# Will this change to a Trainium2 kernel pass its check?

The kernel runs 3 model parts in a row (starcoder3, gmlpb, pe) on the 8 cores of one Trainium2 chip. It is written with Tile and Bass and kept as a source tree under src/, which a build step joins into one file. The check builds it, runs it in the instruction-level simulator with the race detector on, and compares the outputs with a reference. The source before the change passes.

## The change

~~~diff
--- a/src/common/fold.py
+++ b/src/common/fold.py
@@ -20,17 +20,4 @@
     for i in tiles:
         last = pe.e.matmul(o, lhsT=window(s, i, rows), rhs=got[:, i], start=False, stop=i == tiles[-1])
     return b, o, pe.mark(last)
-def fold_halves(s, got, tiles, n, arrived, ring, bias):
-    pe, rows = s.pe, 16 * len(tiles)
-    ones, row, ready = bias
-    b, ps = ring.take(pe)
-    pe.wait(ready)
-    for h in range(2):
-        pe.e.matmul(ps[64 * h : 64 * h + rows, :n], lhsT=ones[:, :rows], rhs=row[:, h * n : (h + 1) * n], start=True, stop=False)
-    pe.wait(*arrived)
-    for i in tiles:
-        for h in range(2):
-            o = ps[64 * h : 64 * h + rows, :n]
-            last = pe.e.matmul(o, lhsT=window(s, i, rows), rhs=got[:, i, h * n : (h + 1) * n], start=False, stop=i == tiles[-1])
-    return b, ps, pe.mark(last)
 
--- a/src/common/norm.py
+++ b/src/common/norm.py
@@ -1,16 +1,5 @@
 from src.common.kit import I32, ALU, AX, EPS
 SEED, C0, C1 = float(0x5F1FFFF9), 1.68191391, 0.703952253
-def rsqrt(s, v, y, t, ready=()):
-    d = s.dve
-    d.wait(*ready)
-    chain = lambda ins: d.wait(d.mark(ins))
-    chain(d.e.tensor_scalar(v, v, 0.0, EPS, ALU.max, ALU.add))
-    chain(d.e.tensor_scalar(t.bitcast(I32), v.bitcast(I32), 1, None, ALU.logical_shift_right))
-    chain(d.e.tensor_scalar(y.bitcast(I32), t.bitcast(I32), -1.0, SEED, ALU.mult, ALU.add))
-    for c0, c1 in ((C0, C1), (1.5, 0.5)):
-        chain(d.e.tensor_tensor(t, y, v, ALU.mult))
-        chain(d.e.scalar_tensor_tensor(t, t, -c1, y, ALU.mult, ALU.mult))
-        chain(d.e.scalar_tensor_tensor(y, t, c0, y, ALU.add, ALU.mult))
 def root(s, v, y, ready):
     s.dve.wait(ready)
     s.pool.wait(s.dve.mark(s.dve.e.tensor_scalar(v, v, EPS, None, ALU.add)), s.m["half"])
@@ -43,8 +32,8 @@
     d.wait(d.mark(d.e.tensor_scalar(tot, tot, 1.0 / width, None, ALU.mult)))
     var, y, t = (small[:, i, :n] for i in range(3))
     d.wait(d.mark(d.e.tensor_tensor(t, tot[:, :, 0], tot[:, :, 0], ALU.mult)))
-    m = d.mark(d.e.tensor_tensor(var, tot[:, :, 1], t, ALU.subtract))
-    rsqrt(s, var, y, t, [m])
+    d.wait(d.mark(d.e.tensor_tensor(var, tot[:, :, 1], t, ALU.subtract)))
+    d.wait(root(s, var, y, d.mark(d.e.tensor_scalar(var, var, 0.0, None, ALU.max))))
 def spread(s, vals, hilo, rows, out, rings):
     dve, pe, act, tiles = s.dve, s.pe, s.act, vals.shape[1]
     dve.wait(dve.mark(dve.e.tensor_copy(hilo[:, :, :, 0], vals)))
--- a/src/gmlp/enter.py
+++ b/src/gmlp/enter.py
@@ -3,12 +3,15 @@
 from src.common.kit import ALU, ACT
 from src.common.vectors import col
 from src.gmlp.config import N, P
+def stats_in(s, x, ready):
+    s.dve.wait(ready)
+    s.m["xstats"] = s.dve.mark(s.dve.e.bn_stats(s.gsm[:P, 0:6], x[:P, :]))
+    return s.m["xstats"]
 def norm_in(s, b, x, ready):
     dve, sm = s.dve, s.gsm
-    dve.wait(*ready)
-    dve.wait(dve.mark(dve.e.bn_stats(sm[:P, 0:6], x)))
+    dve.wait(s.m["xstats"])
     var = dve.mark(dve.e.bn_aggr(sm[:P, 6:8], sm[:P, 0:6]))
-    dve.wait(norm.root(s, sm[:P, 7:8], sm[:P, 8:9], var))
+    dve.wait(norm.root(s, sm[:P, 7:8], sm[:P, 8:9], var), *ready)
     s.m["gxn"] = dve.mark(dve.e.tensor_scalar(s.gxn, x, sm[:P, 6:7], sm[:P, 8:9], ALU.subtract, ALU.mult))
 def turn(s, b, ring):
     pe, marks = s.pe, []
--- a/src/gmlp/order.py
+++ b/src/gmlp/order.py
@@ -6,6 +6,8 @@
     ring, big = s.banks.ring(1, 2), s.banks.ring(3, 4, 0)
     x, ready = s.y0[:64, :512], list(s.m["y0", 0])
     for b in (0, 1):
+        if b:
+            enter.stats_in(s, x, ready)
         enter.norm_in(s, b, x, ready)
         fill(s, 9)
         if b:
@@ -27,7 +29,6 @@
         if b == 0:
             s.sp.wait(s.m["gate"])
             plan.load_win(s, 1, 0, (2,))
-            eplan.load_bias(s)
             down.load(s, 3)
             down.settle(s)
             down.send(s, 0, 4, 1, after=s.m["gate"])
--- a/src/pe/enter.py
+++ b/src/pe/enter.py
@@ -8,17 +8,19 @@
     s.pool.wait(s.m["all1", 0], s.m["block1_over"])
     s.m["exown"] = s.pool.mark(s.pool.e.tensor_copy(s.exown, from_))
 def normalise(s, rings):
-    dve, pe, act = s.dve, s.pe, s.act
+    dve, pe, act, roots = s.dve, s.pe, s.act, []
     dve.wait(s.m["all1", 0], s.m["block1_over"])
+    banks = [r.take(pe) for r in rings]
+    def stats(t):
+        dve.wait(dve.mark(dve.e.bn_stats(s.eln[:, t, 0:6], s.all1[:, t])))
+        var = dve.mark(dve.e.bn_aggr(s.eln[:, t, 6:8], s.eln[:, t, 0:6]))
+        roots.append(norm.root(s, s.eln[:, t, 7:8], s.esmall[:, 0, t : t + 1], var))
+    stats(0)
     for t in range(TILES):
-        last = dve.e.bn_stats(s.eln[:, t, 0:6], s.all1[:, t])
-    dve.wait(dve.mark(last))
-    for t in range(TILES):
-        last = dve.e.bn_aggr(s.eln[:, t, 6:8], s.eln[:, t, 0:6])
-    norm.rsqrt(s, s.eln[:, :, 7], s.esmall[:, 0], s.esmall[:, 1], [dve.mark(last)])
-    banks = [r.take(pe) for r in rings]
-    for t in range(TILES):
+        if t + 1 < TILES:
+            stats(t + 1)
         slot, xn = s.exn.take(dve)
+        dve.wait(roots[t])
         mark = dve.mark(dve.e.tensor_scalar(xn, s.all1[:, t], s.eln[:, t, 6:7], s.esmall[:, 0, t : t + 1], ALU.subtract, ALU.mult))
         pe.wait(mark)
         for k in range(4):
--- a/src/pe/mlp.py
+++ b/src/pe/mlp.py
@@ -1,4 +1,4 @@
-from src.common.fold import fold_halves
+from src.common.fold import window
 from src.common.kit import ALU, ACT
 from src.pe.config import T, TILES
 def up(s, ring):
@@ -14,20 +14,31 @@
     for m, (b, ps, done) in enumerate(blocks):
         i, tmp = s.etmp.take(dve)
         dve.wait(done)
-        x = dve.mark(dve.e.tensor_tensor(tmp[:, 0], ps, rstd, ALU.mult))
+        for c in [slice(128 * t, 128 * t + 128) for t in range(TILES)] if m == 3 else [slice(0, T)]:
+            x = dve.mark(dve.e.tensor_tensor(tmp[:, 0, c], ps[:, c], rstd[:, c], ALU.mult))
+            dve.wait(x)
+            last = dve.mark(dve.e.scalar_tensor_tensor(tmp[:, 1, c], shift[:, c], s.egw[:, m, 0:1], tmp[:, 0, c], ALU.mult, ALU.add))
+            act.wait(last)
+            mark = act.mark(act.e.activation(s.ehid[:, m, c], tmp[:, 1, c], ACT.Gelu_apprx_tanh, bias=s.egw[:, m, 1:2], scale=1.0))
+            s.m["ehid", c.start // 128] = mark
         ring.give(b, x)
-        dve.wait(x)
-        x = dve.mark(dve.e.scalar_tensor_tensor(tmp[:, 1], shift, s.egw[:, m, 0:1], tmp[:, 0], ALU.mult, ALU.add))
-        act.wait(x)
-        mark = act.mark(act.e.activation(s.ehid[:, m], tmp[:, 1], ACT.Gelu_apprx_tanh, bias=s.egw[:, m, 1:2], scale=1.0))
         s.etmp.give(i, mark)
-    s.m["ehid"] = mark
+def scale(s):
+    dve = s.dve
+    dve.wait(s.m["e", "w_down"], s.m["els_m"], s.m["eb_down"])
+    for k in range(4):
+        s.m["e", "w_down"] = dve.mark(dve.e.tensor_tensor(s.ew["w_down"][:, k], s.ew["w_down"][:, k], s.elm, ALU.mult))
+    s.m["ebd"] = dve.mark(dve.e.tensor_tensor(s.ebd, s.ebd, s.elm[:48], ALU.mult))
+def residual(s):
+    x = s.ex2s.rearrange("p R f -> p (R f)")
+    s.dve.wait(s.m["ex2s"], s.m["ebd"])
+    s.m["ex2b"] = s.dve.mark(s.dve.e.tensor_tensor(x, x, s.ebd, ALU.add))
 def down(s, ring):
     pe, marks = s.pe, []
     for j in range(2):
         for t in range(TILES):
             b, ps = ring.take(pe)
-            pe.wait(s.m["e", "w_down"], s.m["ehid"])
+            pe.wait(s.m["e", "w_down"], s.m["ehid", t])
             for k in range(4):
                 last = pe.e.matmul(ps, lhsT=s.ehid[:, k, t * 128 : (t + 1) * 128], rhs=s.ew["w_down"][:, k, j * 512 : (j + 1) * 512], start=k == 0, stop=k == 3)
             done = pe.mark(last)
@@ -38,17 +49,20 @@
             ring.give(b, mark)
             marks.append(mark)
         s.m["egot", j] = s.exchange.scatter(f"edn{j}", s.egot[:, :, j * 512 : (j + 1) * 512], s.epart[:, :, j * 512 : (j + 1) * 512], "R (S p) i f -> S (R p) i f", marks)
-def own(s, ring):
-    dve = s.dve
-    bias = (s.c["ones"][96:97, :48], s.rows_c[96:97, :], s.m["ebd"])
-    b, ps, mark = fold_halves(s, s.egot, range(TILES), 512, [s.m["egot", 0], s.m["egot", 1]], ring, bias)
-    dve.wait(mark, s.m["els_m"], s.m["ex2s"])
-    for j in range(2):
-        js = slice(512 * j, 512 * j + 512)
-        m = dve.mark(dve.e.tensor_tensor(s.y2[:, js], ps[64 * j : 64 * j + 48, :], s.elm[:, js], ALU.mult))
-        dve.wait(m)
-        mark = dve.mark(dve.e.tensor_tensor(s.y2[:, js], s.y2[:, js], s.ex2s.rearrange("p R f -> p (R f)")[:, js], ALU.add))
-        out = s.all2[j][:, :].rearrange("(i s p) f -> s i p f", s=8, p=16)
-        s.m["all2", j] = s.exchange.to_root(f"y2_{j}", lambda rank: [(out[rank], s.y2[:, js])], [mark])
-    ring.give(b, m)
+def seed(s, ring):
+    s.m["y2"] = [ring.take(s.pe) for _ in range(2)]
+    s.pe.wait(s.m["ex2b"], s.m["comb"])
+    for j, (b, ps) in enumerate(s.m["y2"]):
+        s.pe.e.matmul(ps[:48, :], lhsT=s.c["ident"][:48, :48], rhs=s.ex2s.rearrange("p R f -> p (R f)")[:, 512 * j : 512 * j + 512], start=True, stop=False)
+def own(s, j, ring, clock):
+    pe, js = s.pe, slice(512 * j, 512 * j + 512)
+    b, ps = s.m["y2"][j]
+    pe.wait(s.m["egot", j])
+    for t in range(TILES):
+        last = pe.e.matmul(ps[:48, :], lhsT=window(s, t, 48), rhs=s.egot[:, t, js], start=False, stop=t == TILES - 1)
+    clock.wait(pe.mark(last))
+    mark = clock.mark(clock.e.copy(s.y2[:, js], ps[:48, :]) if clock is s.act else clock.e.tensor_copy(s.y2[:, js], ps[:48, :]))
+    ring.give(b, mark)
+    out = s.all2[j][:, :].rearrange("(i s p) f -> s i p f", s=8, p=16)
+    s.m["all2", j] = s.exchange.to_root(f"y2_{j}", lambda rank: [(out[rank], s.y2[:, js])], [mark])
 
--- a/src/pe/order.py
+++ b/src/pe/order.py
@@ -21,6 +21,7 @@
     down.load(s, 5)
     plan.load_scale(s, s.els, "ls_a", None)
     plan.load_scale(s, s.elm, "ls_m", None)
+    plan.load_scale(s, s.ebd, "b_down", None)
     enter.normalise(s, [B(i) for i in (1, 2, 3, 4)])
     fill(s, 5)
     big, small = B(1, 2), B(3, 4)
@@ -53,10 +54,12 @@
     s.preload(ACT.Gelu_apprx_tanh)
     own_ring, out_ring = B(0, 1), B(2, 3)
     fill(s, 12)
+    mlp.scale(s)
     down.settle(s)
     down.send(s, 4)
     out.weight_sums(s, B(4))
     own(3, own_ring)
+    down.send_rows(s, 3, [s.m["emixall"]])
     fill(s, 5)
     warm.keep(s, 3, 4)
     for t in range(3):
@@ -69,14 +72,19 @@
     warm.keep(s, 7, 2)
     out.statistics(s, [B(3), B(4)])
     down.settle(s)
-    down.send_rows(s, 3, [s.m["eh2"]])
+    down.send_rows(s, 4, [s.m["eh2"]])
     down.send(s, 5, after=s.m["eh2"])
     mlp.up(s, B(1, 2, 3, 4))
     out.send_residual(s)
-    warm.keep(s, 6, 0)
+    mlp.residual(s)
+    warm.keep(s, 2, 0)
     mlp.down(s, B(4, 5, 6, 7))
+    y2_ring = B(2, 3)
+    mlp.seed(s, y2_ring)
     own(5, own_ring)
-    warm.keep(s, 6, 3)
-    down.send_rows(s, 4, [s.m["egot", 1]])
-    mlp.own(s, B(1, 2))
+    warm.keep(s, 2, 4)
+    mlp.own(s, 0, y2_ring, s.act)
+    warm.keep(s, 5, 4)
+    down.send_rows(s, 5, [s.m["egot", 1]])
+    mlp.own(s, 1, y2_ring, s.dve)
 
--- a/src/pe/plan.py
+++ b/src/pe/plan.py
@@ -13,7 +13,7 @@
     s.els = c.take("els", [128, 128])
     under = lambda x, name, shape, dtype=F32: region(s, "F", x).take(name, shape, dtype)
     s.etmp = Ring([region(s, "A", 21504 + 3072 * i).take(f"etmp{i}", [128, 2, T], F32) for i in range(2)])
-    s.ehT, s.eh2, s.elm = a.take("ehT", [128, 8, T]), a.take("eh2", [128, 8, T]), a.take("elm", [48, D])
+    s.ehT, s.eh2, s.elm = a.take("ehT", [128, 8, T]), a.take("eh2", [128, 8, T]), a.take("elm", [128, D])
     s.erows = under(f.at_ - f.first, "erows", [2, 2, T], BF)
     s.eq, s.ek, s.evT = (f.take(n, [128, T]) for n in ("eq", "ek", "evT"))
     s.ev = f.take("ev", [128, TILES, 128])
@@ -29,6 +29,7 @@
     assert f.at_ - f.first <= 24 * 1024
     s.ejunk = region(s, "F", 24 * 1024 + 1792).take("ejunk", [128, 128])
     s.epart, s.egot, s.y2 = d.take("epart", [128, TILES, D]), d.take("egot", [128, TILES, D]), d.take("y2", [48, D])
+    s.ebd = region(s, "E", 18432).take("ebd", [48, D])
     s.ebo = region(s, "F", 24 * 1024 + 1536).take("ebo", [1, 128])
     s.all2 = [s.nc.dram_tensor(f"all2_{h}", [T, 512], s.y2.dtype) for h in range(2)]
     s.out1 = s.nc.dram_tensor("out1", [512, 512], s.y2.dtype)
@@ -47,8 +48,6 @@
     st, ins = s.stream, s.ins
     s.m["etab"] = [st.load(r, ins[N + n].rearrange("(p t) w -> p t w", p=128), after) for n, r in zip(("cos", "sin"), s.eraw)]
     s.m["ebo"] = st.load(s.ebo, ins[N + "b_o"].unsqueeze(0))
-def load_bias(s):
-    s.m["ebd"] = s.stream.load(s.rows_c[96:97, :], s.ins[N + "b_down"].unsqueeze(0))
 def load(s, names, after):
     s.sp.wait(*after)
     for n in names:
--- a/src/schedule.py
+++ b/src/schedule.py
@@ -53,7 +53,7 @@
     shown = {"out1": s.out1[:, :]}
     for name, tensors in (("all0", s.all0), ("all2", s.all2)):
         shown |= {(name, i): t[:, :] for i, t in enumerate(tensors)}
-    late = {("all0", 1): s.m["emixall"], ("all0", 2): s.m["eh2"]}
+    late = {("all0", 1): s.m["emixall"], ("all0", 2): s.m["eh2"], ("all0", 3): s.m["eh2"]}
     for key, t in shown.items():
         for count, n in filter(None, (s.m[key], late.get(key))):
             done.setdefault((count.sem, n), []).append(t)
@@ -62,9 +62,9 @@
         done[e.sem, e.n] = []
     done[s.act.sem, s.act.n] = rest + [b[:] for b in s.arena.banks]
 def store(nc, s, outs):
-    for r, (f, n) in enumerate(down.ROWS):
-        nc.sync.dma_start(out=outs[0][:, f * 512 : (f + n) * 512], in_=s.all0[r][:, :])
-        if r == 0:
+    for j in range(6):
+        nc.sync.dma_start(out=outs[0][:, j * 512 : (j + 1) * 512], in_=s.all0[j][:, :])
+        if j == 0:
             nc.sync.dma_start(out=outs[1], in_=s.out1[:, :])
     for h in range(2):
         nc.sync.dma_start(out=outs[2][:, 512 * h : 512 * h + 512], in_=s.all2[h][:, :])
--- a/src/star/down.py
+++ b/src/star/down.py
@@ -3,7 +3,6 @@
 from src.common.plan import region
 from src.star.config import N, CHUNKS, TILES, D
 SLOTS = 3
-ROWS = ((0, 1), (1, 1), (2, 1), (3, 2), (5, 1))
 def place(s):
     b = region(s, "B")
     s.wd = [b.take(f"wd{j}", [128, 6, 512]) for j in range(6)]
@@ -13,7 +12,7 @@
     s.got = [region(s, "G", s.xown_byte + 4096).take("got0", [128, TILES, 512])]
     s.got += [region(s, x, at).take(f"got{j}", [128, TILES, 512]) for j, x, at in ((1, "B", 0), (2, "B", 6144), (3, "D", 24576), (4, "B", 12288), (5, "D", 14336))]
     s.y0 = region(s, "C").take("y0", [80, D])
-    s.all0 = [s.nc.dram_tensor(f"all0_{r}", [640, 512 * n], s.y0.dtype) for r, (_, n) in enumerate(ROWS)]
+    s.all0 = [s.nc.dram_tensor(f"all0_{j}", [640, 512], s.y0.dtype) for j in range(6)]
 def load(s, j, after=()):
     s.m["wd", j] = s.stream.load(s.wd[j], rows(s.ins[N + "w_down"])[:, :, 512 * j : 512 * j + 512], after)
 def load_bias(s):
@@ -55,19 +54,17 @@
     mark = s.exchange.scatter(f"dn{j}_{t0}", s.got[j][:, tiles], s.part[j][:, tiles], "R (S p) i f -> S (R p) i f", [*marks, after])
     s.m.setdefault(("got", j), []).append(mark)
     s.m.setdefault(("part_sent", j), []).append(s.exchange.read)
-def own(s, j, tiles, ring, clock):
+def own(s, j, tiles, ring, clock, stats=None):
     js, first, rows = slice(j * 512, (j + 1) * 512), 16 * tiles[0], 16 * (tiles[-1] + 1)
     res = s.x2s.rearrange("p R f -> p (R f)")[:rows, js]
     b, ps, mark = fold(s, s.got[j], tiles, rows, s.m["got", j], ring, res, s.m["x2s"])
-    clock.wait(mark, *s.m["part_sent", 0])
+    clock.wait(stats(ps, mark) if stats else mark, *s.m["part_sent", 0])
     out, src = s.y0[first:rows, js], ps[first:]
     done = clock.mark(clock.e.copy(out, src) if clock is s.act else clock.e.tensor_copy(out, src))
     ring.give(b, done)
     s.m["folded", j, tiles[0]] = mark
     s.m["y0", j] = [*s.m.get(("y0", j), []), done]
-def send_rows(s, r, after=()):
-    f, w = ROWS[r]
-    out = s.all0[r][:, :].rearrange("(i s p) f -> s i p f", s=8, p=16)
-    ready = [*(m for j in range(f, f + w) for m in s.m["y0", j]), *after]
-    s.m["all0", r] = s.exchange.to_root(f"y0_{r}", lambda rank: [(out[rank], s.y0[:, f * 512 : (f + w) * 512])], ready)
+def send_rows(s, j, after=()):
+    out = s.all0[j][:, :].rearrange("(i s p) f -> s i p f", s=8, p=16)
+    s.m["all0", j] = s.exchange.to_root(f"y0_{j}", lambda rank: [(out[rank], s.y0[:, j * 512 : (j + 1) * 512])], [*s.m["y0", j], *after])
 
--- a/src/star/order.py
+++ b/src/star/order.py
@@ -2,7 +2,7 @@
 from src.common.clock import Count
 from src.common.kit import ACT
 from src.gmlp import plan as gplan
-from src.gmlp import pos
+from src.gmlp import enter, pos
 from src.pe import plan as eplan
 from src.star import attend, down, first, norm2, out, qkv, up
 from src.star.config import N
@@ -177,7 +177,7 @@
     down.load(s, 2)
     gplan.load_wpos1(s)
     gplan.load_bias1(s)
-    down.own(s, 0, range(4), s.down_ring, s.act)
+    down.own(s, 0, range(4), s.down_ring, s.act, lambda ps, mark: enter.stats_in(s, ps, mark))
 def _whole(s, steps):
     for _ in steps:
         pass
~~~

## Review

The diff moves pe biases and row sends. Placement for the last block is in src/pe/plan.py. Where do elm, eh2 and y2 lie, and what is placed in region E up to byte 18432?

~~~text
$ cat -n src/pe/plan.py | sed -n '1,59p'
1	from src.common import softmax
2	from src.common.clock import Ring
3	from src.common.kit import BF, F32, rows
4	from src.common.plan import region
5	from src.pe.config import N, T, D, TILES
6	def place(s):
7	    f, a, c, d, e = region(s, "F"), region(s, "A", 21504), region(s, "C", 6144), region(s, "D"), region(s, "E")
8	    s.ew = {n: e.take("e" + n, [128, k, m]) for n, k, m in (("w_o", 8, 128), ("w_up", 8, 512), ("w_down", 4, D))}
9	    early = region(s, "A", 27648)
10	    s.ew |= {n: early.take("e" + n, [128, 8, 128]) for n in ("w_k", "w_q", "w_v")}
11	    s.all1 = c.take("all1", [128, 4, 512])
12	    s.emixall = c.take("emixall", [128, 8, T])
13	    s.els = c.take("els", [128, 128])
14	    under = lambda x, name, shape, dtype=F32: region(s, "F", x).take(name, shape, dtype)
15	    s.etmp = Ring([region(s, "A", 21504 + 3072 * i).take(f"etmp{i}", [128, 2, T], F32) for i in range(2)])
16	    s.ehT, s.eh2, s.elm = a.take("ehT", [128, 8, T]), a.take("eh2", [128, 8, T]), a.take("elm", [48, D])
17	    s.erows = under(f.at_ - f.first, "erows", [2, 2, T], BF)
18	    s.eq, s.ek, s.evT = (f.take(n, [128, T]) for n in ("eq", "ek", "evT"))
19	    s.ev = f.take("ev", [128, TILES, 128])
20	    s.espread = under(f.at_ - f.first, "espread", [128, 2, T])
21	    s.exn = Ring([f.take(f"exn{i}", [128, 512]) for i in range(3)])
22	    s.epT = Ring([f.take(f"epT{i}", [128, TILES, T]) for i in range(2)])
23	    s.e_soft = softmax.rings(f, "esm", T)
24	    s.ewide = [None, under(f.at_ - f.first, "ewide1", [128, TILES, 128], BF)]
25	    s.ehown, s.emix = f.take("ehown", [128, T]), f.take("emix", [128, T])
26	    s.ex2, s.exown = f.take("ex2", [128, TILES, 128]), f.take("exown", [128, TILES, 128])
27	    s.ehid, s.ex2s = f.take("ehid", [128, 4, T]), f.take("ex2s", [48, 8, 128])
28	    s.ehn = Ring([f.take(f"ehn{i}", [128, 128]) for i in range(2)])
29	    assert f.at_ - f.first <= 24 * 1024
30	    s.ejunk = region(s, "F", 24 * 1024 + 1792).take("ejunk", [128, 128])
31	    s.epart, s.egot, s.y2 = d.take("epart", [128, TILES, D]), d.take("egot", [128, TILES, D]), d.take("y2", [48, D])
32	    s.ebo = region(s, "F", 24 * 1024 + 1536).take("ebo", [1, 128])
33	    s.all2 = [s.nc.dram_tensor(f"all2_{h}", [T, 512], s.y2.dtype) for h in range(2)]
34	    s.out1 = s.nc.dram_tensor("out1", [512, 512], s.y2.dtype)
35	    g = region(s, "G", 2304, 4864)
36	    s.ecos, s.esin = g.take("ecos", [128, T]), g.take("esin", [128, T])
37	    s.eraw = [g.take(f"eraw{i}", [128, TILES, 32]) for i in range(2)]
38	    q = region(s, "G", s.xown_byte, s.xown_byte + 4096)
39	    r = region(s, "G", s.xown_byte + 8192, s.q_byte)
40	    s.ewide[0] = r.take("ewide0", [128, TILES, 128])
41	    s.e_rope = [Ring([x.take(f"erope_{n}{i}", [128, T]) for i in range(2)]) for n, x in zip("sab", (q, q, r))]
42	    s.est, s.egot_st, s.etot = q.take("est", [128, TILES, 2], F32), q.take("egot_st", [128, 8, TILES, 2], F32), q.take("etot", [128, TILES, 2], F32)
43	    s.egb, s.egw, s.evals = q.take("egb", [128, 8, 2]), q.take("egw", [128, 4, 2], F32), q.take("evals", [128, TILES, 2], F32)
44	    s.ehilo = q.take("ehilo", [128, TILES, 2, 2])
45	    s.esmall, s.eln = q.take("esmall", [128, 3, TILES], F32), q.take("eln", [128, TILES, 8], F32)
46	def load_early(s, after):
47	    st, ins = s.stream, s.ins
48	    s.m["etab"] = [st.load(r, ins[N + n].rearrange("(p t) w -> p t w", p=128), after) for n, r in zip(("cos", "sin"), s.eraw)]
49	    s.m["ebo"] = st.load(s.ebo, ins[N + "b_o"].unsqueeze(0))
50	def load_bias(s):
51	    s.m["ebd"] = s.stream.load(s.rows_c[96:97, :], s.ins[N + "b_down"].unsqueeze(0))
52	def load(s, names, after):
53	    s.sp.wait(*after)
54	    for n in names:
55	        s.m["e", n] = s.stream.load(s.ew[n], rows(s.ins[N + n]))
56	def load_scale(s, out, name, after):
57	    s.m["e" + name] = s.stream.load(out, s.ins[N + name].partition_broadcast(out.shape[0]), [after])
58	def store_y1(s):
59	    s.m["out1"] = s.stream.load(s.out1[:, :].rearrange("(i p) f -> p i f", p=128), s.all1, [s.m["all1", 0], s.m["all1", 3]])
~~~

Region E takes w_o, w_up and w_down from byte 0, and ebd goes to byte 18432; elm sits behind eh2 in A and grows to 128 rows. The widths in the take lines put w_down's end at 2048+8192+8192=18432, where ebd begins. Which tiles do src/star and src/gmlp take in A and E, which ebd at 18432 and the wider elm would share?

~~~text
$ grep -rnE 'region\(s, "?[AEx]"?|for .* in .*\("(j|A|E)"|\b[ae]\.take\(' src
src/pe/plan.py:7:    f, a, c, d, e = region(s, "F"), region(s, "A", 21504), region(s, "C", 6144), region(s, "D"), region(s, "E")
src/pe/plan.py:8:    s.ew = {n: e.take("e" + n, [128, k, m]) for n, k, m in (("w_o", 8, 128), ("w_up", 8, 512), ("w_down", 4, D))}
src/pe/plan.py:9:    early = region(s, "A", 27648)
src/pe/plan.py:15:    s.etmp = Ring([region(s, "A", 21504 + 3072 * i).take(f"etmp{i}", [128, 2, T], F32) for i in range(2)])
src/pe/plan.py:16:    s.ehT, s.eh2, s.elm = a.take("ehT", [128, 8, T]), a.take("eh2", [128, 8, T]), a.take("elm", [48, D])
src/common/softmax.py:16:    ei, e = r.e.take(act)
src/gmlp/plan.py:5:    s.win = [region(s, x).take(f"win{b}", [128, 2, 4, 1536]) for b, x in enumerate("EF")]
src/star/down.py:10:    s.bd = region(s, "E", 24576).take("bd", [128, 384])
src/star/down.py:12:    s.part += [region(s, "A", 5120 * (j % SLOTS)).take(f"part{j}", [128, TILES, 512]) for j in range(1, 6)]
src/star/down.py:14:    s.got += [region(s, x, at).take(f"got{j}", [128, TILES, 512]) for j, x, at in ((1, "B", 0), (2, "B", 6144), (3, "D", 24576), (4, "B", 12288), (5, "D", 14336))]
src/star/up.py:6:    s.wu = region(s, "A").take("wu", [128, 24, 768])
~~~

Win0 in E is 2*4*1536*2=24576 bytes, so ebd (18432 to 20480) lies in it; wu in A covers elm. Star's part tiles end at 15360 in A. Which gmlp loads write win0 and rows_c, and where does gsm lie?

~~~text
$ cat -n src/gmlp/plan.py | sed -n '1,46p'
1	from src.common.kit import F32, rows
2	from src.common.plan import region
3	from src.gmlp.config import N
4	def place(s):
5	    s.win = [region(s, x).take(f"win{b}", [128, 2, 4, 1536]) for b, x in enumerate("EF")]
6	    places = [[("C", 6144), ("C", 12288)], [("E", 24576), ("A", 15360)]]
7	    s.wout = [[region(s, *x).take(f"wout{b}_{h}", [128, 6, 512]) for h, x in enumerate(p)] for b, p in enumerate(places)]
8	    d = region(s, "D")
9	    s.wpos_raw = d.take("wpos_raw", [128, 4, 512])
10	    s.gs = [d.take(f"gs{b}", [128, 192]) for b in (0, 1)]
11	    s.bs = [d.take(f"bs{b}", [128, 192]) for b in (0, 1)]
12	    s.rows_a = d.take("rows_a", [128, 1024])
13	    old = region(s, "G", s.xown_byte)
14	    s.posT = [old.take(f"posT{b}", [128, 4, 512]) for b in (0, 1)]
15	    s.gX = d.take("gX", [64, 512])
16	    s.gxn, s.ghT = d.take("gxn", [64, 512]), d.take("ghT", [128, 4, 64])
17	    s.uv = d.take("uv", [128, 1536])
18	    s.sv, s.mixed = d.take("sv", [128, 4, 192]), d.take("mixed", [128, 4, 192])
19	    s.gate, s.gpT = d.take("gate", [64, 8, 192]), d.take("gpT", [128, 12, 64])
20	    s.gsm = d.take("gsm", [128, 48], F32)
21	    d.at_ = max(d.at_, d.first + 20 * 1024)
22	    s.rows_c, s.y1 = d.take("rows_c", [128, 1024]), d.take("y1", [64, 512])
23	    assert d.at_ <= d.first + 24 * 1024
24	    s.bin_rows, s.bout_rows = [s.rows_a, s.rows_c], [s.rows_a[96:97, :512], s.rows_a[96:97, 512:]]
25	def load_wout(s, b, h, after=()):
26	    mark = s.stream.load(s.wout[b][h], rows(s.ins[N + f"w_out{b}"])[:, 6 * h : 6 * h + 6], after)
27	    s.m.setdefault(("wout", b), []).append(mark)
28	def _rows(s, out, b):
29	    return [s.stream.load(out[32 * i : 32 * i + 1, :], b[i * 1024 : (i + 1) * 1024].unsqueeze(0)) for i in range(3)]
30	def load_wpos0(s, after):
31	    s.m["wpos", 0] = s.stream.load(s.wpos_raw, rows(s.ins[N + "w_pos0"]), after)
32	def load_rows(s, after):
33	    s.sp.wait(*after)
34	    s.m["bin", 0] = _rows(s, s.rows_a, s.ins[N + "b_in0"])
35	    s.m["bout"] = [s.stream.load(s.bout_rows[b], s.ins[N + f"b_out{b}"].unsqueeze(0)) for b in (0, 1)]
36	def load_gains(s, b):
37	    for t, n in ((s.gs[b], f"g_s{b}"), (s.bs[b], f"b_s{b}")):
38	        s.m.setdefault("gsbs", []).append(s.stream.load(t, s.ins[N + n].partition_broadcast(128)))
39	def load_win(s, b, side, ks=range(0, 4, 2), after=()):
40	    w = rows(s.ins[N + f"w_in{b}"])[:, :, 1536 * side : 1536 * side + 1536]
41	    for k in ks:
42	        s.m.setdefault(("win", b, side), []).append(s.stream.load(s.win[b][:, side, k : k + 2], w[:, k : k + 2], after))
43	def load_wpos1(s):
44	    s.m["wpos", 1] = s.stream.load(s.wpos_raw, rows(s.ins[N + "w_pos1"]), s.m["pos_turned", 0])
45	def load_bias1(s):
46	    s.m["bin", 1] = _rows(s, s.rows_c, s.ins[N + "b_in1"])
~~~

Where in src/gmlp/order.py are the two blocks' win reads and the closing marks?

~~~text
$ cat -n src/gmlp/order.py | sed -n '1,48p'
1	from src.gmlp import enter, gate, plan, pos
2	from src.pe import plan as eplan
3	from src.star import down
4	from src.star.order import fill
5	def run(s):
6	    ring, big = s.banks.ring(1, 2), s.banks.ring(3, 4, 0)
7	    x, ready = s.y0[:64, :512], list(s.m["y0", 0])
8	    for b in (0, 1):
9	        enter.norm_in(s, b, x, ready)
10	        fill(s, 9)
11	        if b:
12	            down.send(s, 1)
13	            down.own(s, 0, range(4, 5), s.down_ring, s.act)
14	        else:
15	            s.sp.wait(s.m["wu_over"])
16	            eplan.load(s, ("w_k", "w_q", "w_v"), ())
17	            plan.load_wout(s, 1, 1)
18	        enter.turn(s, b, ring)
19	        enter.seed(s, b, big)
20	        fill(s, 2)
21	        enter.project(s, b, big)
22	        if b:
23	            down.send_rows(s, 0, [s.m["sv"]])
24	            plan.load_wout(s, 1, 0, [s.m["sv"]])
25	        fill(s, 21)
26	        gate.mix(s, b, s.banks.ring(1, 2, 3, 4))
27	        if b == 0:
28	            s.sp.wait(s.m["gate"])
29	            plan.load_win(s, 1, 0, (2,))
30	            eplan.load_bias(s)
31	            down.load(s, 3)
32	            down.settle(s)
33	            down.send(s, 0, 4, 1, after=s.m["gate"])
34	        else:
35	            down.load(s, 4, [s.m["gate"]])
36	        gate.seed(s, b, s.banks.ring(0), x, ready)
37	        if b == 0:
38	            fill(s, 4)
39	            pos.turn(s, 1, ring)
40	            fill(s, 5)
41	        else:
42	            fill(s, 13)
43	        out = (s.gX, s.y1)[b]
44	        ready = gate.leave(s, b, s.banks.ring(1, 2, 3), out)
45	        down.settle(s)
46	        x = out
47	    gate.send(s, ready)
48	    s.m["block1_over"] = [(s.pe, s.pe.n), (s.dve, s.dve.n), (s.act, s.act.n)]
~~~

Which engine reads win0, gsm and gxn in src/gmlp/enter.py, and after which waits?

~~~text
$ cat -n src/gmlp/enter.py | sed -n '1,66p'
1	from src.common import norm
2	from src.common.banks import half
3	from src.common.kit import ALU, ACT
4	from src.common.vectors import col
5	from src.gmlp.config import N, P
6	def norm_in(s, b, x, ready):
7	    dve, sm = s.dve, s.gsm
8	    dve.wait(*ready)
9	    dve.wait(dve.mark(dve.e.bn_stats(sm[:P, 0:6], x)))
10	    var = dve.mark(dve.e.bn_aggr(sm[:P, 6:8], sm[:P, 0:6]))
11	    dve.wait(norm.root(s, sm[:P, 7:8], sm[:P, 8:9], var))
12	    s.m["gxn"] = dve.mark(dve.e.tensor_scalar(s.gxn, x, sm[:P, 6:7], sm[:P, 8:9], ALU.subtract, ALU.mult))
13	def turn(s, b, ring):
14	    pe, marks = s.pe, []
15	    for clock, ks in ((s.dve, (0, 1, 2)), (s.act, (3,))):
16	        i, ps = ring.take(pe)
17	        pe.wait(s.m["gxn"])
18	        for k in ks:
19	            last = pe.e.transpose(half(ps)[:, k * 64 : (k + 1) * 64], s.gxn[:, k * 128 : (k + 1) * 128], s.c["ident"][:P, :P])
20	        done = pe.mark(last)
21	        clock.wait(done)
22	        for k in ks:
23	            out, src, g, c = s.ghT[:, k], half(ps)[:, k * 64 : (k + 1) * 64], col(s, N + f"g_a{b}", k), col(s, N + f"b_a{b}", k)
24	            ins = clock.e.activation(out, src, ACT.Identity, bias=c, scale=g) if clock is s.act else clock.e.tensor_scalar(out, src, g, c, ALU.mult, ALU.add)
25	            mark = clock.mark(ins)
26	        ring.give(i, mark)
27	        marks.append(mark)
28	    s.m["ghT"] = marks
29	def _seed(s, b, c, ring):
30	    i, ps = ring.take(s.pe)
31	    s.pe.wait(s.m["bin", b])
32	    for h in (0, 1):
33	        r, at = slice(32 * (c // 1024), 32 * (c // 1024) + 1), c % 1024 + 256 * h
34	        s.pe.e.matmul(ps[64 * h : 64 * h + 64, :256], lhsT=s.c["ones"][r, :P], rhs=s.bin_rows[b][r, at : at + 256], start=True, stop=False)
35	    return i, ps
36	def seed(s, b, ring):
37	    s.m["seeded"] = [_seed(s, b, 1536 + 512 * j, ring) for j in range(3)]
38	def project(s, b, ring):
39	    pe, act, dve, sm = s.pe, s.act, s.dve, s.gsm
40	    for side, to in ((1, slice(64, 128)), (0, slice(0, 64))):
41	        for j in range(3):
42	            c = 1536 * side + 512 * j
43	            i, ps = s.m["seeded"][j] if side else _seed(s, b, c, ring)
44	            pe.wait(s.m["ghT"], s.m["win", b, side])
45	            for k in range(4):
46	                for h in (0, 1):
47	                    last = pe.e.matmul(ps[64 * h : 64 * h + 64, :256], lhsT=s.ghT[:, k], rhs=s.win[b][:, side, k, 512 * j + 256 * h : 512 * j + 256 * h + 256], start=False, stop=k == 3)
48	            act.wait(pe.mark(last), *s.m.get("uv_free", []))
49	            for h in (0, 1):
50	                g = act.mark(act.e.activation(s.uv[to, 512 * j + 256 * h : 512 * j + 256 * h + 256], ps[64 * h : 64 * h + 64, :256], ACT.Gelu_apprx_tanh))
51	            ring.give(i, g)
52	            if side:
53	                dve.wait(g)
54	                s.m["vstats"] = dve.mark(dve.e.bn_stats(sm[64:, 12 + 6 * j : 18 + 6 * j], s.uv[64:, j * 512 : (j + 1) * 512]))
55	        if side:
56	            send_side(s, b)
57	    s.m["gelu"] = g
58	def send_side(s, b):
59	    dve, sm = s.dve, s.gsm
60	    dve.wait(s.m["vstats"])
61	    var = dve.mark(dve.e.bn_aggr(sm[64:, 6:8], sm[64:, 12:30].rearrange("p (a b) -> p a b", b=6)))
62	    dve.wait(norm.root(s, sm[64:, 7:8], sm[64:, 8:9], var))
63	    v = s.uv[64:, :]
64	    done = dve.mark(dve.e.tensor_scalar(v, v, sm[64:, 6:7], sm[64:, 8:9], ALU.subtract, ALU.mult))
65	    s.m["sv"] = s.exchange.scatter(f"sv{b}", s.sv, v, "R (i p) (S f) -> S (R p) i f", [done], p=16)
66	    s.m["v_sent"] = s.exchange.read
~~~

Win0 halves, gsm in D behind gpT, and block1_over counts were shown; half 0 of wout1 sits at E 24576 and half 1 at A 15360. Hazards: ebd over win0, wider elm, lost fold_halves and rsqrt, early gsm write. What does root do on pool, and which marks order it in src/common/norm.py?

~~~text
$ cat -n src/common/norm.py | sed -n '1,68p'
1	from src.common.kit import I32, ALU, AX, EPS
2	SEED, C0, C1 = float(0x5F1FFFF9), 1.68191391, 0.703952253
3	def rsqrt(s, v, y, t, ready=()):
4	    d = s.dve
5	    d.wait(*ready)
6	    chain = lambda ins: d.wait(d.mark(ins))
7	    chain(d.e.tensor_scalar(v, v, 0.0, EPS, ALU.max, ALU.add))
8	    chain(d.e.tensor_scalar(t.bitcast(I32), v.bitcast(I32), 1, None, ALU.logical_shift_right))
9	    chain(d.e.tensor_scalar(y.bitcast(I32), t.bitcast(I32), -1.0, SEED, ALU.mult, ALU.add))
10	    for c0, c1 in ((C0, C1), (1.5, 0.5)):
11	        chain(d.e.tensor_tensor(t, y, v, ALU.mult))
12	        chain(d.e.scalar_tensor_tensor(t, t, -c1, y, ALU.mult, ALU.mult))
13	        chain(d.e.scalar_tensor_tensor(y, t, c0, y, ALU.add, ALU.mult))
14	def root(s, v, y, ready):
15	    s.dve.wait(ready)
16	    s.pool.wait(s.dve.mark(s.dve.e.tensor_scalar(v, v, EPS, None, ALU.add)), s.m["half"])
17	    half = s.half[v.base_partition() : v.base_partition() + v.shape[0], : v.shape[1]]
18	    return s.pool.mark(s.pool.e.tensor_tensor(y, v, half, ALU.pow))
19	def rsqrt1(s, v, y, t, w):
20	    d = s.dve
21	    chain = lambda ins: d.wait(d.mark(ins))
22	    d.e.tensor_scalar(w[:, 0:1], v, -C1, -C1 * EPS, ALU.mult, ALU.add)
23	    d.e.tensor_scalar(w[:, 1:2], v, -0.5, -0.5 * EPS, ALU.mult, ALU.add)
24	    chain(d.e.tensor_scalar(v, v, EPS, None, ALU.add))
25	    chain(d.e.tensor_scalar(t.bitcast(I32), v.bitcast(I32), 1, None, ALU.logical_shift_right))
26	    chain(d.e.tensor_scalar(y.bitcast(I32), t.bitcast(I32), -1.0, SEED, ALU.mult, ALU.add))
27	    for i, c0 in enumerate((C0, 1.5)):
28	        chain(d.e.tensor_scalar(t, y, w[:, i : i + 1], y, ALU.mult, ALU.mult))
29	        chain(d.e.scalar_tensor_tensor(y, t, c0, y, ALU.add, ALU.mult))
30	def finish1(s, got, c, width, arrived):
31	    d = s.dve
32	    d.wait(arrived)
33	    chain = lambda ins: d.wait(d.mark(ins))
34	    chain(d.e.tensor_reduce(c[:, 0:2], got.rearrange("p R t -> p t R"), AX.X, ALU.add))
35	    chain(d.e.tensor_scalar(c[:, 0:2], c[:, 0:2], 1.0 / width, None, ALU.mult))
36	    chain(d.e.scalar_tensor_tensor(c[:, 2:3], c[:, 0:1], c[:, 0:1], c[:, 1:2], ALU.mult, ALU.subtract))
37	    chain(d.e.tensor_scalar(c[:, 2:3], c[:, 2:3], -1.0, 0.0, ALU.mult, ALU.max))
38	    rsqrt1(s, c[:, 2:3], c[:, 3:4], c[:, 4:5], c[:, 5:7])
39	def finish(s, got, tot, small, n, width, arrived):
40	    d = s.dve
41	    d.wait(arrived)
42	    d.wait(d.mark(d.e.tensor_reduce(tot, got.rearrange("p R i t -> p i t R"), AX.X, ALU.add)))
43	    d.wait(d.mark(d.e.tensor_scalar(tot, tot, 1.0 / width, None, ALU.mult)))
44	    var, y, t = (small[:, i, :n] for i in range(3))
45	    d.wait(d.mark(d.e.tensor_tensor(t, tot[:, :, 0], tot[:, :, 0], ALU.mult)))
46	    m = d.mark(d.e.tensor_tensor(var, tot[:, :, 1], t, ALU.subtract))
47	    rsqrt(s, var, y, t, [m])
48	def spread(s, vals, hilo, rows, out, rings):
49	    dve, pe, act, tiles = s.dve, s.pe, s.act, vals.shape[1]
50	    dve.wait(dve.mark(dve.e.tensor_copy(hilo[:, :, :, 0], vals)))
51	    split = dve.mark(dve.e.tensor_tensor(hilo[:, :, :, 1], vals, hilo[:, :, :, 0], ALU.subtract))
52	    marks, n = [split, split], tiles * 128
53	    def evacuate(j, last, dst, src, b):
54	        clock = (dve, act)[j]
55	        clock.wait(pe.mark(last))
56	        marks[j] = clock.mark(clock.e.tensor_copy(dst, src) if clock is dve else clock.e.copy(dst, src))
57	        rings[j].give(b, marks[j])
58	    for j in range(2):
59	        b, ps = rings[j].take(pe)
60	        pe.wait(split)
61	        for t in range(tiles):
62	            last = pe.e.matmul(ps[:2, t * 128 : (t + 1) * 128], lhsT=hilo[:, t, j], rhs=s.c["ident"], start=True, stop=True)
63	        evacuate(j, last, rows[:, j], ps[:2, :n], b)
64	    for j in range(2):
65	        b, ps = rings[j].take(pe)
66	        pe.wait(marks[j])
67	        evacuate(j, pe.e.matmul(ps[:, :n], lhsT=s.c["ones"][:2, :], rhs=rows[:, j], start=True, stop=True), out[:, j], ps[:, :n], b)
68	    return marks
~~~

Root runs a pool power against s.half cut to v's width, so finish with n columns needs that width. Where are half and comb set, and which lines use rsqrt, fold_halves, load_bias, ROWS, rows_c or norm.finish?

~~~text
$ grep -rnE 's\.half\b|"half"|"comb"|s\.comb\b|rsqrt\(|fold_halves|eplan\.|ROWS|rows_c|norm\.finish\(|norm\.root\(|\.gsm\b|to_root\(|m\["ebd"\]' src
src/pe/mlp.py:1:from src.common.fold import fold_halves
src/pe/mlp.py:43:    bias = (s.c["ones"][96:97, :48], s.rows_c[96:97, :], s.m["ebd"])
src/pe/mlp.py:44:    b, ps, mark = fold_halves(s, s.egot, range(TILES), 512, [s.m["egot", 0], s.m["egot", 1]], ring, bias)
src/pe/mlp.py:52:        s.m["all2", j] = s.exchange.to_root(f"y2_{j}", lambda rank: [(out[rank], s.y2[:, js])], [mark])
src/pe/plan.py:51:    s.m["ebd"] = s.stream.load(s.rows_c[96:97, :], s.ins[N + "b_down"].unsqueeze(0))
src/pe/enter.py:18:    norm.rsqrt(s, s.eln[:, :, 7], s.esmall[:, 0], s.esmall[:, 1], [dve.mark(last)])
src/pe/out.py:57:    norm.finish(s, s.egot_st, s.etot, s.esmall, TILES, D, s.m["est"])
src/schedule.py:34:    s.sink, s.eps, s.half, s.bq_scaled = small[:, 0:1], small[:, 1:2], small[:, 2:5], small[:, 5:8]
src/schedule.py:35:    s.comb = g.take("comb", [128, 144])
src/schedule.py:49:    eplan.place(s)
src/schedule.py:65:    for r, (f, n) in enumerate(down.ROWS):
src/common/norm.py:3:def rsqrt(s, v, y, t, ready=()):
src/common/norm.py:16:    s.pool.wait(s.dve.mark(s.dve.e.tensor_scalar(v, v, EPS, None, ALU.add)), s.m["half"])
src/common/norm.py:17:    half = s.half[v.base_partition() : v.base_partition() + v.shape[0], : v.shape[1]]
src/common/norm.py:47:    rsqrt(s, var, y, t, [m])
src/common/fold.py:4:    pool, comb = s.pool, s.comb
src/common/fold.py:10:    s.m["comb"] = mark
src/common/fold.py:12:    return s.comb[:, MIDDLE - 16 * i : MIDDLE - 16 * i + rows]
src/common/fold.py:17:    pe.wait(ready, s.m["comb"])
src/common/fold.py:23:def fold_halves(s, got, tiles, n, arrived, ring, bias):
src/common/exchange.py:33:    def to_root(self, name, parts_of, after=()):
src/gmlp/order.py:16:            eplan.load(s, ("w_k", "w_q", "w_v"), ())
src/gmlp/order.py:30:            eplan.load_bias(s)
src/gmlp/plan.py:20:    s.gsm = d.take("gsm", [128, 48], F32)
src/gmlp/plan.py:22:    s.rows_c, s.y1 = d.take("rows_c", [128, 1024]), d.take("y1", [64, 512])
src/gmlp/plan.py:24:    s.bin_rows, s.bout_rows = [s.rows_a, s.rows_c], [s.rows_a[96:97, :512], s.rows_a[96:97, 512:]]
src/gmlp/plan.py:46:    s.m["bin", 1] = _rows(s, s.rows_c, s.ins[N + "b_in1"])
src/gmlp/enter.py:7:    dve, sm = s.dve, s.gsm
src/gmlp/enter.py:11:    dve.wait(norm.root(s, sm[:P, 7:8], sm[:P, 8:9], var))
src/gmlp/enter.py:39:    pe, act, dve, sm = s.pe, s.act, s.dve, s.gsm
src/gmlp/enter.py:59:    dve, sm = s.dve, s.gsm
src/gmlp/enter.py:62:    dve.wait(norm.root(s, sm[64:, 7:8], sm[64:, 8:9], var))
src/star/down.py:6:ROWS = ((0, 1), (1, 1), (2, 1), (3, 2), (5, 1))
src/star/down.py:16:    s.all0 = [s.nc.dram_tensor(f"all0_{r}", [640, 512 * n], s.y0.dtype) for r, (_, n) in enumerate(ROWS)]
src/star/down.py:69:    f, w = ROWS[r]
src/star/down.py:72:    s.m["all0", r] = s.exchange.to_root(f"y0_{r}", lambda rank: [(out[rank], s.y0[:, f * 512 : (f + w) * 512])], ready)
src/star/order.py:19:    s.m["half"] = s.pool.mark(s.pool.e.memset(s.half, -0.5))
src/star/order.py:160:    eplan.load_early(s, [(s.act, s.act.n)])
~~~

Half is three columns of small, set by a pool memset, and norm.finish has one caller, with TILES columns, in pe/out.py. What sets gate in src/gmlp/gate.py, and after which marks, since sp waits it before the loads into E?

~~~text
$ cat -n src/gmlp/gate.py | sed -n '1,66p'
1	from src.common.banks import half
2	from src.common.kit import ALU, ACT
3	from src.common.vectors import col
4	from src.gmlp.config import N, P
5	def mix(s, b, ring):
6	    dve, pe, act = s.dve, s.pe, s.act
7	    full = [128, 4, 192]
8	    dve.wait(s.m["sv"], *s.m["gsbs"])
9	    dve.wait(dve.mark(dve.e.tensor_tensor(s.sv, s.sv, s.gs[b].unsqueeze(1).to_broadcast(full), ALU.mult)))
10	    ready = dve.mark(dve.e.tensor_tensor(s.sv, s.sv, s.bs[b].unsqueeze(1).to_broadcast(full), ALU.add))
11	    pe.wait(ready, *s.m["posT", b])
12	    marks = []
13	    for p in range(4):
14	        i, ps = ring.take(pe)
15	        o, bias, clock = ps[:, :192], col(s, N + f"b_pos{b}", p), (act, dve)[p % 2]
16	        for r in range(4):
17	            last = pe.e.matmul(o, lhsT=s.posT[b][:, r, p * 128 : (p + 1) * 128], rhs=s.sv[:, r], start=r == 0, stop=r == 3)
18	        clock.wait(pe.mark(last), *s.m.get("mixed_free", []))
19	        if clock is act:
20	            mark = act.mark(act.e.activation(s.mixed[:, p], o, ACT.Identity, bias=bias, scale=1.0))
21	        else:
22	            mark = dve.mark(dve.e.tensor_scalar(s.mixed[:, p], o, bias, None, ALU.add))
23	        ring.give(i, mark)
24	        marks.append(mark)
25	    s.m["gate"] = s.exchange.scatter(f"gate{b}", s.gate, s.mixed, "R (S p) i f -> S (i p) R f", marks)
26	    s.m["mixed_free"] = [s.exchange.read]
27	def seed(s, b, ring, x, ready):
28	    i, ps = s.m["out_bank"] = ring.take(s.pe)
29	    s.pe.wait(s.m["bout"], *ready)
30	    for lhsT, rhs in ((s.c["ones"][96:97, :P], s.bout_rows[b]), (s.c["ident"][:P, :P], x)):
31	        for h in (0, 1):
32	            s.pe.e.matmul(ps[64 * h : 64 * h + 64, :256], lhsT=lhsT, rhs=rhs[:, 256 * h : 256 * h + 256], start=rhs is not x, stop=False)
33	def leave(s, b, ring, out):
34	    dve, pe, act = s.dve, s.pe, s.act
35	    u, gate, thirds = s.uv[:P, :], s.gate.rearrange("p R f -> p (R f)"), []
36	    dve.wait(s.m["gate"], s.m["gelu"])
37	    for j in range(3):
38	        c = slice(512 * j, 512 * j + 512)
39	        mark = dve.mark(dve.e.tensor_tensor(u[:, c], u[:, c], gate[:, c], ALU.mult))
40	        i, ps = ring.take(pe)
41	        pe.wait(mark)
42	        for k in range(4):
43	            last = pe.e.transpose(half(ps)[:, k * 64 : (k + 1) * 64], u[:, (4 * j + k) * 128 : (4 * j + k + 1) * 128], s.c["ident"][:P, :P])
44	        done = pe.mark(last)
45	        clock = (act, act, dve)[j]
46	        clock.wait(done)
47	        dst, src = s.gpT[:, 4 * j : 4 * j + 4], half(ps)[:, :256].rearrange("p (k t) -> p k t", k=4)
48	        thirds.append(clock.mark(clock.e.copy(dst, src) if clock is act else clock.e.tensor_copy(dst, src)))
49	        ring.give(i, thirds[-1])
50	    s.m["uv_free"] = [done, s.m["v_sent"]]
51	    i, ps = s.m["out_bank"]
52	    pe.wait(s.m["wout", b])
53	    for k in range(12):
54	        pe.wait(thirds[k // 4])
55	        for h in (0, 1):
56	            last = pe.e.matmul(ps[64 * h : 64 * h + 64, :256], lhsT=s.gpT[:, k], rhs=s.wout[b][k // 6][:, k % 6, 256 * h : 256 * h + 256], start=False, stop=k == 11)
57	    done = pe.mark(last)
58	    dve.wait(done)
59	    act.wait(done)
60	    marks = [dve.mark(dve.e.tensor_copy(out[:, :256], ps[:P, :256])), act.mark(act.e.copy(out[:, 256:], ps[P:, :256]))]
61	    ring.give(i, *marks)
62	    return marks
63	def send(s, ready):
64	    for first, n in ((0, 3), (3, 1)):
65	        out, in_ = s.all1[:, first : first + n], s.y1[16 * first : 16 * (first + n)]
66	        s.m["all1", first] = s.exchange.gather(f"y1_{first}", out, in_, "R (i p) f -> S (R p) i f", ready, p=16)
~~~

Gate is a scatter after mix marks, and mix stands behind project on PE, so the sp wait orders win0's reads before the E loads. What do wu_over, fill and the tail of src/star/order.py emit before own of piece 0, where stats_in now writes gsm?

~~~text
$ cat -n src/star/order.py | sed -n '118,196p'
118	    for _ in range(5):
119	        next(s.attention)
120	        warm.keep(s, 2, 1)
121	    for t in range(5):
122	        for third, _ in enumerate(out.tile(s, t, wo)):
123	            next(s.attention, None)
124	            if t in (2, 3) and third == 1:
125	                norm2.turn(s, t - 2, s.flip_ring)
126	        norm2.send_stats(s, t)
127	        if t in (1, 2):
128	            norm2.normalise(s, t - 1)
129	            down.add_bias(s, t - 1)
130	    s.preload(ACT.Gelu_apprx_tanh)
131	    s.m["attention_over"] = [(s.pe, s.pe.n), (s.dve, s.dve.n), (s.act, s.act.n), (s.pool, s.pool.n), *s.m["mix_read"]]
132	    ring = B(2, 3, 4)
133	    s.down_ring = B(5, 6, 7)
134	    norm2.normalise(s, 2)
135	    for m in range(6):
136	        _whole(s, up.block(s, 0, m, ring))
137	        if m % 2:
138	            t = 2 + m // 2
139	            norm2.turn(s, t, s.flip_ring)
140	            down.add_bias(s, t)
141	            if t < 4:
142	                norm2.normalise(s, t + 1)
143	    down.send_residual(s)
144	    for m in range(6):
145	        _whole(s, up.block(s, 1, m, ring))
146	        if m == 0:
147	            up0_over = [(s.pe, s.pe.n)]
148	    s.sp.wait(s.m["h2", 4], *s.m["attention_over"], *(s.m["acc", 1, j] for j in range(3)), s.m["vT", 1], s.m["kv_read", 1])
149	    down.load(s, 0)
150	    gplan.load_wpos0(s, up0_over)
151	    down.load(s, 1)
152	    gplan.load_wout(s, 0, 0)
153	    gplan.load_gains(s, 0)
154	    gplan.load_wout(s, 0, 1)
155	    gplan.load_win(s, 0, 0)
156	    gplan.load_win(s, 1, 1)
157	    gplan.load_rows(s, [(s.pe, s.pe.n)])
158	    gplan.load_win(s, 1, 0, (0,))
159	    gplan.load_gains(s, 1)
160	    eplan.load_early(s, [(s.act, s.act.n)])
161	    for m in range(6):
162	        _whole(s, up.block(s, 2, m, ring))
163	        if m == 1:
164	            for t in range(3):
165	                _whole(s, down.partial(s, 0, t, s.down_ring, (s.dve, s.act)[t % 2]))
166	            down.send(s, 0, 0, 3)
167	    up2_over = [(s.pe, s.pe.n)]
168	    s.bulk = _bulk(s)
169	    fill(s, 24)
170	    down.settle(s)
171	    _whole(s, down.partial(s, 0, 3, s.down_ring, s.dve))
172	    down.send(s, 0, 3, 1)
173	    fill(s, 4)
174	    pos.turn(s, 0, B(1, 2))
175	    fill(s, 5)
176	    s.sp.wait(*up2_over, *s.m["got", 0])
177	    down.load(s, 2)
178	    gplan.load_wpos1(s)
179	    gplan.load_bias1(s)
180	    down.own(s, 0, range(4), s.down_ring, s.act)
181	def _whole(s, steps):
182	    for _ in steps:
183	        pass
184	    down.settle(s)
185	def _bulk(s):
186	    for m in range(6):
187	        down.settle(s)
188	        yield from up.block(s, 3, m, s.down_ring)
189	    s.m["wu_over"] = (s.pe, s.pe.n)
190	    for j, t in [(0, 4)] + [(j, t) for j in range(1, 6) for t in range(5)]:
191	        down.settle(s)
192	        yield from down.partial(s, j, t, s.down_ring, s.act)
193	def fill(s, n):
194	    down.settle(s)
195	    for _ in range(n):
196	        next(s.bulk, None)
~~~

The tail shows up chunks 0 to 2 on PE before the fold, and a fill of 24 steps that begins chunk 3 before partial for tile 3. Does src/star/config.py put tile 3 before the last chunk?

~~~text
$ grep -rnE . src/star/config.py
1:N = "starcoder3_"
2:T, D = 640, 3072
3:TILES = 5
4:SCALE = 0.088388348
5:A, B = (0, 384), (384, 256)
6:PASSES = (A, B)
7:CHUNKS = ((0, 1), (1, 2), (3, 1), (4, 1))
~~~

Which lines of src/star read or write h2, so that gsm's early write in D can be matched with every access?

~~~text
$ grep -rnE 's\.h2\b|"h2"|h_read' src/star
src/star/down.py:53:        marks.append(s.exchange.signal("free", [s.m["residual_sent"], *s.m["h_read"]]))
src/star/norm2.py:15:    s.h2 = region(s, "D").take("h2", [128, TILES, 8, 3, 128])
src/star/norm2.py:37:    s.m["h2", t] = s.exchange.gather(f"h{t}", s.h2[:, t], s.hown[t], "R p h t -> S p R h t", [mark])
src/star/norm2.py:38:    s.m["h_read"] = [*s.m.get("h_read", []), s.exchange.read]
src/star/order.py:148:    s.sp.wait(s.m["h2", 4], *s.m["attention_over"], *(s.m["acc", 1, j] for j in range(3)), s.m["vT", 1], s.m["kv_read", 1])
src/star/up.py:16:    pe.wait(*(s.m["h2", t] for t in range(f, f + n)))
src/star/up.py:21:        last = pe.e.matmul(ps[:, :w], lhsT=s.wu[:, k, m * 128 : (m + 1) * 128], rhs=s.h2[:, f : f + n, k // 3, k % 3], start=k == 0, stop=k == 23)
~~~

CHUNKS puts tile 3 in up block 2, and PE alone is shown reading h2 in star, so gsm's early write is closed. Error margins were not shown, so rounding stays open, as does the semaphore total. Does the changed kernel pass?

## Verdict

1. The change scales w_down and b_down by ls_m beforehand, seeds PSUM with the residual, splits row sends, reads the input statistics of gmlp block 0 from PSUM and replaces rsqrt by the pool root.
2. ebd at E 18432 begins where w_down ends (2048+8192+8192) and lies in win0. Project reads win0 before mix on PE; gate follows mix, and sp waits gate (gmlp/order.py 28) before these loads. elm's added rows lie in wu, and sp waits wu_over (line 15).
3. gsm lies at D 20992, inside h2 tile 3. CHUNKS gives tile 3 to up block 2, ahead of the fold on PE. stats_in waits the fold's mark; act waits stats before the bank is returned.
4. Root waits half, three columns wide, and dve waits each root.
5. Banks 2 and 3 are held from seed to own; the fold uses 0 or 1. Each chunk of ehid has its mark, and act is in order.
6. residual waits the ex2s arrival and ebd; down waits the scaled w_down.
7. Row 3 waits y0 and emixall.
8. The risk that weighs most is the additional bf16 rounding of w_down and ex2s. The tolerance was not seen, so it stays open, likely harmless. The semaphore total also stays open. Expected: a pass.

Forecast: passes.

## The check

~~~text
tile_stack_starcoder3_gmlpb_pe.py: 40 modules, 1871 lines
Relative error of output 0 in the simulator: 5.228e-03
Relative error of output 1 in the simulator: 7.953e-03
Relative error of output 2 in the simulator: 8.751e-03
1 passed
~~~

## What the pass rests on

The forecast of a pass held, with relative errors up to 8.751e-03. In normalise, roots[t] is the one wait between pool's write of esmall and dve's read. Does src/ now hold that wait once in pe/enter.py, and what else waits on roots or pool marks there?

~~~text
$ grep -rnE 'roots|esmall|pool' src/pe
src/pe/order.py:14:    enter.own_columns(s, s.pid["pool"])
src/pe/plan.py:46:    s.esmall, s.eln = q.take("esmall", [128, 3, TILES], F32), q.take("eln", [128, TILES, 8], F32)
src/pe/enter.py:8:    s.pool.wait(s.m["all1", 0], s.m["block1_over"])
src/pe/enter.py:9:    s.m["exown"] = s.pool.mark(s.pool.e.tensor_copy(s.exown, from_))
src/pe/enter.py:11:    dve, pe, act, roots = s.dve, s.pe, s.act, []
src/pe/enter.py:17:        roots.append(norm.root(s, s.eln[:, t, 7:8], s.esmall[:, 0, t : t + 1], var))
src/pe/enter.py:23:        dve.wait(roots[t])
src/pe/enter.py:24:        mark = dve.mark(dve.e.tensor_scalar(xn, s.all1[:, t], s.eln[:, t, 6:7], s.esmall[:, 0, t : t + 1], ALU.subtract, ALU.mult))
src/pe/out.py:57:    norm.finish(s, s.egot_st, s.etot, s.esmall, TILES, D, s.m["est"])
src/pe/out.py:58:    mean, rstd, vals = s.etot[:, :, 0], s.esmall[:, 1], s.evals
~~~

Does the race detector's description in lib/concourse say whether it orders accesses by semaphores or by simulated time?

~~~text
$ grep -rnE 'RaceCondition|[Rr]ace [Dd]etect|happens.before|vector clock' lib/concourse
(library or docs, not printed)
~~~

The enter.py lines printed show one wait on roots, at line 23, and no other pool wait by dve there; ordering by semaphores or by time was not shown. Does the detector name the missing order once line 23 is gone?

The wait dve.wait(roots[t]) at line 23 of src/pe/enter.py orders the pool power that writes s.esmall[:, 0, t] before the dve tensor_scalar that reads it as the scale of xn. The old rsqrt ran on dve with a wait after each step; the change replaces its seed and refinement steps by one power on pool, and root makes pool wait on dve but not the reverse. Without line 23 the printed lines show nothing that orders the read after the write, so a race on esmall should be reported.

~~~diff
--- a/src/pe/enter.py
+++ b/src/pe/enter.py
@@ -20,7 +20,6 @@
         if t + 1 < TILES:
             stats(t + 1)
         slot, xn = s.exn.take(dve)
-        dve.wait(roots[t])
         mark = dve.mark(dve.e.tensor_scalar(xn, s.all1[:, t], s.eln[:, t, 6:7], s.esmall[:, 0, t : t + 1], ALU.subtract, ALU.mult))
         pe.wait(mark)
         for k in range(4):
~~~

A data race: the race detector likely raises RaceCondition on esmall, between the pool tensor_tensor with pow and the dve tensor_scalar of normalise in src/pe/enter.py; the build likely succeeds.

~~~text
tile_stack_starcoder3_gmlpb_pe.py: 40 modules, 1870 lines
E   concourse.bass_interp.WorkerRaceCondition: Worker process crashed during simulation: 3 (exit code 1), 7 (exit code 1)
E   Worker 3 raised bass_rust.RaceCondition: Single-core race (core 2)
E   READ(timed_kernel/esmall_307) without proper synchronization with prior op WRITE(timed_kernel/esmall_307) which is Pool instruction #71, but this READ is only synchronized with Pool instructions through #66.
E   Prior Instruction I-23335 :  PL TensorTensor wait:S[dve]>=274 out=[dt.float32@timed_kernel/esmall_307_set:[[9, 128], [1, 1]]] in=[dt.float32@timed_kernel/eln_308_set+7:[[24, 128], [1, 1]], dt.float32@timed_kernel/small_108_set+2:[[8, 128], [1, 1]]] op=AluOpType.pow  update:S[pool]++1 layer=timed_kernel
E   Current Instruction I-23343 : DVE TensorScalarPtr out=[dt.bfloat16@timed_kernel/exn0_259_set:[[512, 128], [1, 512]]] in=[dt.bfloat16@timed_kernel/all1_245_set:[[2048, 128], [1, 512]], dt.float32@timed_kernel/eln_308_set+6:[[24, 128], [1, 1]], dt.float32@timed_kernel/esmall_307_set:[[9, 128], [1, 1]]] op0=AluOpType.subtract reverse0=False op1=AluOpType.mult reverse1=False apply_transpose=False is_tensor_scalar_addr=False is_scalar_tensor_tensor=False is_tensor_tensor_scan=False negate_second_output=False  update:S[dve]++1 layer=timed_kernel
E   Prior WRITE AP: PhysicalAccessPattern(ap=[[9, 128], [1, 1]], offset=0, dtype=dt.float32, dynamic_ap_info=None, memref='timed_kernel/esmall_307', memsetref='timed_kernel/esmall_307_set', shape_register=None, bass_ap=None)
E   Current READ AP: PhysicalAccessPattern(ap=[[9, 128], [1, 1]], offset=0, dtype=dt.float32, dynamic_ap_info=None, memref='timed_kernel/esmall_307', memsetref='timed_kernel/esmall_307_set', shape_register=None, bass_ap=None)
E   Shadow view of prior WRITE:1918
E   Shadow view of current READ:1918
E   Prior Instruction Traceback:
E     File "test_sim_stack_starcoder3_gmlpb_pe.py", line 1161, in test_tile_stack_starcoder3_gmlpb_pe
E       _rtest()
E     File "test_sim_stack_starcoder3_gmlpb_pe.py", line 867, in test_tile_stack_starcoder3_gmlpb_pe
E       _ret = tile_stack_starcoder3_gmlpb_pe_kernel(tc, ins, outs)
E     File "src/main.py:16, in tile_stack_starcoder3_gmlpb_pe_kernel
E       schedule__run(tc, {k: whole(v) for k, v in ins.items()}, [whole(o) for o in outs])
E     File "src/schedule.py:24, in schedule__run
E       pe_order__run(s)
E     File "src/pe/order.py:25, in pe_order__run
E       pe_enter__normalise(s, [B(i) for i in (1, 2, 3, 4)])
E     File "src/pe/enter.py:18, in pe_enter__normalise
E       stats(0)
E     File "src/pe/enter.py:17, in stats
E       roots.append(common_norm__root(s, s.eln[:, t, 7:8], s.esmall[:, 0, t : t + 1], var))
E     File "src/common/norm.py:7, in common_norm__root
E       return s.pool.mark(s.pool.e.tensor_tensor(y, v, half, common_kit__ALU.pow))
E   Current Instruction Traceback:
E     File "test_sim_stack_starcoder3_gmlpb_pe.py", line 1161, in test_tile_stack_starcoder3_gmlpb_pe
E       _rtest()
E     File "test_sim_stack_starcoder3_gmlpb_pe.py", line 867, in test_tile_stack_starcoder3_gmlpb_pe
E       _ret = tile_stack_starcoder3_gmlpb_pe_kernel(tc, ins, outs)
E     File "src/main.py:16, in tile_stack_starcoder3_gmlpb_pe_kernel
E       schedule__run(tc, {k: whole(v) for k, v in ins.items()}, [whole(o) for o in outs])
E     File "src/schedule.py:24, in schedule__run
E       pe_order__run(s)
E     File "src/pe/order.py:25, in pe_order__run
E       pe_enter__normalise(s, [B(i) for i in (1, 2, 3, 4)])
E     File "src/pe/enter.py:23, in pe_enter__normalise
E       mark = dve.mark(dve.e.tensor_scalar(xn, s.all1[:, t], s.eln[:, t, 6:7], s.esmall[:, 0, t : t + 1], common_kit__ALU.subtract, common_kit__ALU.mult))
E   caused by RuntimeError: in instruction I-23343: OpDebugInfo(OpDebugInfoData { op_name: None, tensorizer_id: None, filename: Some("tile_stack_starcoder3_gmlpb_pe.py"), lineno: Some(1506), bass_funcname: Some("pe_enter__normalise"), kernel_name: Some("test_tile_stack_starcoder3_gmlpb_pe:timed_kernel"), 
E   (The other workers' errors are in this exception's `raised`, and on stderr.)
1 failed
~~~

## Why

The changed kernel passed, with relative errors up to 8.751e-03. In src/pe/enter.py, normalise now has pool compute the power that writes esmall, and dve reads it as a factor; dve.wait(roots[t]) orders the two. With that line alone removed, worker 3 (core 2) raised RaceCondition: the dve read of esmall was synchronized with Pool instructions only through #66, while the write was #71. That run isolates this one wait. The runs do not isolate the other parts, such as ebd in region E, the early gsm write, banks 2 and 3, or the row sends. In these runs, normalise's read of esmall held where dve first waited on the mark of the instruction that wrote it, and failed where that wait was gone.

Read before the verdict: src/pe/plan.py:1-59, src/gmlp/plan.py:1-46, src/gmlp/order.py:1-48, src/gmlp/enter.py:1-66, src/common/norm.py:1-68, src/gmlp/gate.py:1-66, src/star/order.py:118-196.
